# Will this change to a Trainium2 kernel pass its check?

The kernel runs 3 model parts in a row (pythia1b, helium, granmoe) on the 8 cores of one Trainium2 chip. It is written with Tile and Bass and kept as a source tree under src/, which a build step joins into one file. The check builds it, runs it in the instruction-level simulator with the race detector on, and compares the outputs with a reference. The source before the change passes.

## The change

~~~diff
--- a/src/schedule.py
+++ b/src/schedule.py
@@ -68,15 +68,17 @@
         up.tiles(k, s, LATE, (6, 7))
         s.frees(k.mark["scores"], p.q, p.k)
     with Section(k) as s:
-        k.stream.run(s, granmoe_load.cache(k, "v"))
         tables.residual(k, s)
         rotation.spread(k, s)
     rotation.emit(k)
     with Section(k) as s:
         down.tiles(k, s, LATE, EVEN)
     k.x.scatter_parts(p.recv[LATE][0][:], p.part[LATE][0][:])
+    values = granmoe_load.cache(k, "v")
     with Section(k) as s:
-        down.tiles(k, s, LATE, ODD)
+        wait(k.nc.sync, down.tiles(k, s, LATE, ODD[:4]))
+        k.stream.run(s, values[:2])
+        down.tiles(k, s, LATE, ODD[4:])
     k.x.scatter_parts(p.recv[LATE][1][:], p.part[LATE][1][:])
 def late_exchange(k):
     p = k.py
@@ -84,7 +86,10 @@
         up.tiles(k, s, EARLY, (0,))
         wait(k.nc.vector, k.mark["hid", EARLY, 0])
         fold.tile_on_dve(k, s, LATE, 0)
-        up.tiles(k, s, EARLY, (1, 2, 3))
+        up.tiles(k, s, EARLY, (1, 2))
+        wait(k.nc.sync, (k.pe, k.pe.n))
+        k.stream.run(s, granmoe_load.cache(k, "v")[2:])
+        up.tiles(k, s, EARLY, (3,))
         fold.tile_on_dve(k, s, LATE, 1)
         up.tiles(k, s, EARLY, (4,))
     for j in range(2):
@@ -93,9 +98,10 @@
     nc, p = k.nc, k.py
     with Section(k) as s:
         last = [(f, *up.product(k, s, EARLY, f)) for f in (5, 6, 7)]
-        for one in last:
+        for one in last[:2]:
             up.finish(k, s, EARLY, *one)
         gains = helium_norm.gains(k, s, 0)
+        up.finish(k, s, EARLY, *last[2])
         odd_weights(k, s, gains[0], last[-1][-1])
         gains += helium_norm.gains(k, s, 1)
         nc.scalar.preload_act_table(ACT.Sqrt)
@@ -109,7 +115,9 @@
         gate.finish(k, s, made, roots[0])
     rows.send(k, p.late_rows, p.rows[LATE])
     with Section(k) as s:
-        down.tiles(k, s, EARLY, EVEN[:4])
+        down.tiles(k, s, EARLY, EVEN)
+    k.x.scatter_parts(p.recv[EARLY][0][:], p.part[EARLY][0][:])
+    with Section(k) as s:
         helium_down.tiles(k, s, range(8))
     k.x.scatter_parts(k.he.recv[0][:], k.he.part[0][:])
     with Section(k) as s:
@@ -127,24 +135,21 @@
 def granmoe(k):
     p, he = k.py, k.he
     with Section(k) as s:
-        down.tiles(k, s, EARLY, EVEN[4:5])
+        down.tiles(k, s, EARLY, ODD[:1])
         helium_fold.tile(k, s, 0)
     k.x.send(k.gr.y1[:], he.own[0][:, LAST], repeat="R p t -> S p R t")
     k.x.scatter_parts(he.recv[1][:], he.part[1][:])
     with Section(k) as s:
         k.nc.scalar.preload_act_table(ACT.Sqrt)
-        down.tiles(k, s, EARLY, EVEN[5:])
-        down.tiles(k, s, EARLY, ODD[:2])
+        down.tiles(k, s, EARLY, ODD[1:5])
         h, squared = granmoe_norm.rows(k, s)
         root = granmoe_norm.root(k, s, squared)
         there = granmoe_project.emit(k, s, h, root)
-    k.x.scatter_parts(p.recv[EARLY][0][:], p.part[EARLY][0][:])
     with Section(k) as s:
-        down.tiles(k, s, EARLY, ODD[2:3])
+        down.tiles(k, s, EARLY, ODD[5:6])
         new, _ = granmoe_project.turn(k, s, there)
-        down.tiles(k, s, EARLY, ODD[3:4])
+        down.tiles(k, s, EARLY, ODD[6:])
         folded = helium_fold.tile_on_dve(k, s, 1)
-        down.tiles(k, s, EARLY, ODD[4:])
         helium_fold.arrived(k, s)
     k.x.scatter_parts(p.recv[EARLY][1][:], p.part[EARLY][1][:])
     with Section(k) as s:
~~~

## Review

The diff moves the granmoe value-cache loads, the EARLY down tiles and their scatter_parts within src/schedule.py. Which statements, sections and sends stand around the first hunk?

~~~text
$ cat -n src/schedule.py | sed -n '1,80p'
1	from src.common import rows, setup, warm
2	from src.common.exchange import Exchange
3	from src.common.kernel import Kernel
4	from src.common.names import ACT, ENG
5	from src.common.order import Section, wait
6	from src.granmoe import keys, load as granmoe_load, mix as granmoe_mix, norm as granmoe_norm, output, project as granmoe_project
7	from src.granmoe import rotation, scores as granmoe_scores
8	from src.granmoe.plan import Plan as GranmoePlan
9	from src.helium import down as helium_down, fold as helium_fold, gate, load as helium_load, norm as helium_norm
10	from src.helium.config import LAST
11	from src.helium.plan import Plan as HeliumPlan
12	from src.pythia1b import down, fold, load, mix, norm, project, scores, tables, up
13	from src.pythia1b.config import EARLY, LATE
14	from src.pythia1b.plan import Plan as PythiaPlan
15	EVEN, ODD = range(0, 16, 2), range(1, 16, 2)
16	def run(tc, ins, outs):
17	    k = Kernel(tc, ins, outs)
18	    setup.place(k)
19	    k.py, k.he, k.gr = PythiaPlan(k), HeliumPlan(k), GranmoePlan(k)
20	    targets = [*k.py.recv[LATE], *k.py.recv[EARLY], *k.py.y, k.gr.y1, *k.he.recv, k.gr.recv, k.he.rows, *k.py.rows[EARLY]]
21	    with tc.manual_schedule():
22	        setup.early(k)
23	        first_loads(k)
24	        k.x = Exchange(k, [t[:] for t in targets] + [k.py.late_rows[:, :, :, :]], 17)
25	        first_rows(k)
26	        attention_and_late_rows(k)
27	        late_exchange(k)
28	        helium(k)
29	        granmoe(k)
30	        ends(k)
31	        k.x.close()
32	    k.arena.close()
33	def first_loads(k):
34	    with Section(k) as s:
35	        load.rows(k, s)
36	        k.nc.scalar.preload_act_table(ACT.Sqrt)
37	        k.stream.batch(s, k.small[5], load.angles(k) + granmoe_load.angles(k), k.nc.scalar)
38	        k.stream.batch(s, k.small[0], k.vectors[0].loads(), k.nc.sync)
39	        k.stream.batch(s, k.small[1], k.vectors[1].loads(), k.nc.sync)
40	        wait(k.nc.gpsimd, k.mark["x", 2])
41	        s.frees(k.pool.up(k.nc.gpsimd.memset(k.py.seen[:], 0.0)), k.py.seen)
42	def first_rows(k):
43	    load.own_columns(k)
44	    with Section(k) as s:
45	        for name, marks in zip(("w_k", "w_q", "w_v"), (k.stream.run(s, w) for w in load.projections(k))):
46	            for i, mark in enumerate(marks):
47	                k.mark[name, i] = mark
48	        k.stream.run(s, load.weights(k))
49	        vectors, more = norm.emit(k, s)
50	        project.emit(k, s, vectors, more)
51	def attention_and_late_rows(k):
52	    p = k.py
53	    with Section(k) as s:
54	        k.stream.run(s, helium_load.gate_up(k, 0))
55	        rest = scores.emit(k, s)
56	        up.tiles(k, s, LATE, (0,))
57	        project.turn_values(k, s)
58	        for one in rest:
59	            scores.divide(k, s, *one)
60	        up.tiles(k, s, LATE, (1, 2))
61	        mix.turn(k, s, LATE)
62	        up.tiles(k, s, LATE, (3,))
63	        mix.values(k, s, LATE)
64	        up.tiles(k, s, LATE, (4,))
65	        mix.turn(k, s, EARLY)
66	        up.tiles(k, s, LATE, (5,))
67	        mix.values(k, s, EARLY)
68	        up.tiles(k, s, LATE, (6, 7))
69	        s.frees(k.mark["scores"], p.q, p.k)
70	    with Section(k) as s:
71	        k.stream.run(s, granmoe_load.cache(k, "v"))
72	        tables.residual(k, s)
73	        rotation.spread(k, s)
74	    rotation.emit(k)
75	    with Section(k) as s:
76	        down.tiles(k, s, LATE, EVEN)
77	    k.x.scatter_parts(p.recv[LATE][0][:], p.part[LATE][0][:])
78	    with Section(k) as s:
79	        down.tiles(k, s, LATE, ODD)
80	    k.x.scatter_parts(p.recv[LATE][1][:], p.part[LATE][1][:])
~~~

Lines 51-80 show the v cache streamed at line 71 before rotation, with late down tiles in two sections after it; first_rows and the exchange stand before. Next come the other hunks of the diff: which sends, folds, norm gains and down tiles follow in late_exchange, helium and granmoe, and in which order?

~~~text
$ cat -n src/schedule.py | sed -n '81,160p'
81	def late_exchange(k):
82	    p = k.py
83	    with Section(k) as s:
84	        up.tiles(k, s, EARLY, (0,))
85	        wait(k.nc.vector, k.mark["hid", EARLY, 0])
86	        fold.tile_on_dve(k, s, LATE, 0)
87	        up.tiles(k, s, EARLY, (1, 2, 3))
88	        fold.tile_on_dve(k, s, LATE, 1)
89	        up.tiles(k, s, EARLY, (4,))
90	    for j in range(2):
91	        k.x.gather_tiles(p.y[j][:], p.own[LATE][j][:])
92	def helium(k):
93	    nc, p = k.nc, k.py
94	    with Section(k) as s:
95	        last = [(f, *up.product(k, s, EARLY, f)) for f in (5, 6, 7)]
96	        for one in last:
97	            up.finish(k, s, EARLY, *one)
98	        gains = helium_norm.gains(k, s, 0)
99	        odd_weights(k, s, gains[0], last[-1][-1])
100	        gains += helium_norm.gains(k, s, 1)
101	        nc.scalar.preload_act_table(ACT.Sqrt)
102	        wait(nc.scalar, last[-1][-1])
103	        total = helium_norm.squares(k, s)
104	        roots = []
105	        made = gate.products(k, s, gains, {
106	            6: lambda _: rows.turn(k, s, p.own[LATE], (0, 1), p.rows[LATE], p.rows[LATE][:, :, 0]),
107	            10: lambda _: roots.append(helium_norm.root(k, s, total)),
108	        })
109	        gate.finish(k, s, made, roots[0])
110	    rows.send(k, p.late_rows, p.rows[LATE])
111	    with Section(k) as s:
112	        down.tiles(k, s, EARLY, EVEN[:4])
113	        helium_down.tiles(k, s, range(8))
114	    k.x.scatter_parts(k.he.recv[0][:], k.he.part[0][:])
115	    with Section(k) as s:
116	        helium_down.tiles(k, s, range(8, 16))
117	        output.zeros(k, s)
118	def odd_weights(k, s, here, up_done):
119	    wait(k.nc.sync, here)
120	    marks = k.stream.run(s, helium_load.gate_up(k, 1))
121	    for half in range(2):
122	        k.mark["weights", 8 + 4 * half] = marks[2 * half:2 * half + 2]
123	    k.stream.run(s, helium_load.down(k) + granmoe_load.output(k))
124	    wait(k.nc.gpsimd, up_done)
125	    wait(k.nc.sync, keys.pad(k, s))
126	    k.stream.run(s, granmoe_load.cache(k, "k") + granmoe_load.projections(k))
127	def granmoe(k):
128	    p, he = k.py, k.he
129	    with Section(k) as s:
130	        down.tiles(k, s, EARLY, EVEN[4:5])
131	        helium_fold.tile(k, s, 0)
132	    k.x.send(k.gr.y1[:], he.own[0][:, LAST], repeat="R p t -> S p R t")
133	    k.x.scatter_parts(he.recv[1][:], he.part[1][:])
134	    with Section(k) as s:
135	        k.nc.scalar.preload_act_table(ACT.Sqrt)
136	        down.tiles(k, s, EARLY, EVEN[5:])
137	        down.tiles(k, s, EARLY, ODD[:2])
138	        h, squared = granmoe_norm.rows(k, s)
139	        root = granmoe_norm.root(k, s, squared)
140	        there = granmoe_project.emit(k, s, h, root)
141	    k.x.scatter_parts(p.recv[EARLY][0][:], p.part[EARLY][0][:])
142	    with Section(k) as s:
143	        down.tiles(k, s, EARLY, ODD[2:3])
144	        new, _ = granmoe_project.turn(k, s, there)
145	        down.tiles(k, s, EARLY, ODD[3:4])
146	        folded = helium_fold.tile_on_dve(k, s, 1)
147	        down.tiles(k, s, EARLY, ODD[4:])
148	        helium_fold.arrived(k, s)
149	    k.x.scatter_parts(p.recv[EARLY][1][:], p.part[EARLY][1][:])
150	    with Section(k) as s:
151	        rows.turn(k, s, he.own, (0, 1), he.rows, he.rows[:, :, :, 0], folded)
152	        folded = fold.tile(k, s, EARLY, 0)
153	    rows.send_tiles(k, he.rows)
154	    with Section(k) as s:
155	        turned = keys.pairs(k, s, range(12))
156	        wait(k.nc.sync, turned[5])
157	        rows.turn(k, s, p.own[EARLY], (0,), p.rows[EARLY][0], p.rows[EARLY][0][:, :, 0], folded)
158	        there = granmoe_scores.emit(k, s, turned)
159	        folded = fold.tile(k, s, EARLY, 1)
160	        there = granmoe_mix.turn(k, s, there)
~~~

Lines 92-100 and 118-126 show odd_weights making sync wait for gains[0] and gpsimd for the mark of the last up product; the diff puts the third up.finish after the first gains. From those calls: which tiles do up.product and up.finish read, write and free, on which engines, and what guards each weight tile?

~~~text
$ cat -n src/pythia1b/up.py | sed -n '1,50p'
1	from src.common import matmul
2	from src.common.names import ACT, ALU, P
3	from src.common.order import wait
4	from src.pythia1b import norm
5	from src.pythia1b.config import HALF, K, LATE, columns
6	def product(k, s, half, f):
7	    p = k.py
8	    bank = k.banks.next(s)
9	    first = columns(half).start
10	    n = HALF + 2 if half == LATE else HALF
11	    pairs = [(p.w_up[c // 4][:, c % 4, f * P:(f + 1) * P], p.hm[:, c, first:first + n]) for c in range(K)]
12	    done = matmul.group(k, bank, bank.f[:, 0:n], pairs)
13	    s.frees(done, p.hm, *p.w_up)
14	    return bank, done
15	def finish(k, s, half, f, bank, done):
16	    nc, p = k.nc, k.py
17	    pre, kept, m = p.pre[f % 4], p.folded[:, 6 + f, :], None
18	    if half == LATE:
19	        wait(nc.vector, done)
20	        m = k.dve.up(nc.vector.tensor_tensor(out=kept, in0=bank.f[:, HALF:HALF + 2], in1=p.up_bias[:, f, :], op=ALU.add))
21	        s.frees(m, p.up_bias)
22	    m = norm.centre(k, bank, done, HALF, columns(half), pre, kept[:, 0:1], m, k.mark.get(("pre", f % 4)))
23	    wait(nc.scalar, m)
24	    there = k.act.up(nc.scalar.activation(out=p.hid[half][f][:], in_=pre[:], func=ACT.Gelu_apprx_tanh, bias=kept[:, 1:2], scale=1.0))
25	    k.mark["hid", half, f] = k.mark["pre", f % 4] = there
26	    s.frees(there, p.hid[half][f], pre, p.folded)
27	    s.frees(m, p.mean, p.root, p.folded)
28	def tiles(k, s, half, which):
29	    for f in which:
30	        finish(k, s, half, f, *product(k, s, half, f))
~~~

Lines 6-27 of up.py show product freeing p.hm and p.w_up at the matmul mark, finish reading p.pre and p.folded and writing p.hid. The possible hazards are pre, mean, root or folded bytes shared with helium_norm's gains, and banks or cache bytes reused early. Where are these tiles placed?

~~~text
$ grep -rnE 'arena|\.root\b|\.mean\b|\.folded\b|\.pre\b|w_up\b|\bover|gains' src/pythia1b/plan.py
5:        a = k.arena.place
14:        self.w_up = [a("mlp", 8192 * (1 + i), f"w_up{i}", [P, 4, 1024], BF, (0, 6)) for i in range(4)]
22:        self.mean = a("part", 6144, "mean_bc", [P, ROWS], F32, (2, 8))
23:        self.root = a("part", 7680, "root_bc", [P, ROWS], F32, (2, 8))
25:        self.pre = [a("part", 9216 + 768 * i, f"pre{i}", [P, HALF], F32, (3, 8)) for i in range(4)]
26:        self.folded = a("const", 1632, "folded", [P, 14, 2], F32, (2, 6))
~~~

The helium plan decides what gains overwrite. Which tiles does HeliumPlan place, at what offsets, and do they lie on bytes that pythia's mean, root, pre or folded tiles still hold?

~~~text
$ cat -n src/helium/plan.py | sed -n '1,50p'
1	from src.common.names import BF, F32, P
2	from src.helium.config import FF, ROWS, UNITS
3	class Plan:
4	    def __init__(self, k):
5	        a = k.arena.place
6	        self.w_gate = [a("early", 28160 * j, f"w_gate{j}", [P, 8, UNITS], BF, (3, 8)) for j in range(2)]
7	        self.w_up = [a("early", 28160 * j + 14080, f"h_w_up{j}", [P, 8, UNITS], BF, (3, 8)) for j in range(2)]
8	        self.w_down = [a("mlp", 8192 * (1 + i), f"h_w_down{i}", [P, 2, 2048], BF, (8, 9)) for i in range(3)]
9	        self.w_down.append(a("mlp", 32768, "h_w_down3", [P, 1, 2048], BF, (8, 9)))
10	        self.g = [a("early", 56320 + 768 * i, f"g{i}", [P, ROWS], F32, (8, 8)) for i in range(2)]
11	        self.u = [a("early", 57856 + 768 * i, f"u{i}", [P, ROWS], F32, (8, 8)) for i in range(2)]
12	        self.root = a("early", 59392, "root", [P, ROWS], F32, (8, 8))
13	        self.sq = [a("hm", 9216 + 1536 * i, f"sq{i}", [P, 4, ROWS], BF, (8, 8)) for i in range(2)]
14	        self.acc = [a("small", at, f"h_acc{i}", [P, 2, ROWS], F32, (8, 8)) for i, at in enumerate((9472, 1408))]
15	        self.sums = a("small", 11008, "h_sums", [P, ROWS], BF, (8, 8))
16	        self.seen = a("small", 9472, "h_seen", [1, 16], BF, (10, 10))
17	        self.h = [a("part", 3072 * j, f"h{j}", [P, 8, ROWS], BF, (8, 8)) for j in range(2)]
18	        self.hid = [a("hid", 384 * f, f"h_hid{f}", [P, ROWS], BF, (8, 9)) for f in range(len(FF))]
19	        self.part = [a("part", 6144 + 3072 * j, f"h_part{j}", [P, 8, ROWS], BF, (9, 10)) for j in range(2)]
20	        self.recv = [a("late", 3072 * j, f"h_recv{j}", [P, 8, ROWS], BF, (9, 11)) for j in range(2)]
21	        self.own = [a("small", 7680 + 384 * j, f"h_own{j}", [P, ROWS], BF, (10, 11)) for j in range(2)]
22	        self.rows = a("mlp", 8192, "h_rows", [96, 2, 2, 8, P], BF, (10, 11))
~~~

HeliumPlan lines 8-9 put h_w_down at mlp 8192 onward, where grep shows pythia w_up at 8192 times 1+i; the h tiles lie in part 0-6143, below mean. Hazard: odd_weights overwrites w_up that product 7 reads. On which engine does gains compute, and what does it wait for and return?

~~~text
$ cat -n src/helium/norm.py | sed -n '1,50p'
1	from src.common import rms, setup
2	from src.common.names import ACT, ALU
3	from src.common.order import wait
4	from src.helium.config import EPS, K, ROWS
5	def gains(k, s, j):
6	    nc, p = k.nc, k.he
7	    marks = [k.dve.up(nc.vector.tensor_scalar_mul(p.h[j][:, r, :], k.py.y[j][:, r, :], k.col("helium_g_m", 2 * r + j))) for r in range(8)]
8	    s.frees(marks[-1], k.py.y[j])
9	    return marks
10	def squares(k, s):
11	    nc, p = k.nc, k.he
12	    read, total = [None, None], None
13	    for c in range(4):
14	        j, r = divmod(4 * c, 8)
15	        sq, acc = p.sq[c % 2], p.acc[min(c, 1)]
16	        wait(nc.scalar, read[c % 2])
17	        there = k.act.up(nc.scalar.activation(out=sq[:], in_=k.py.y[j][:, r:r + 4, :], func=ACT.Square))
18	        s.frees(there, k.py.y[j])
19	        wait(nc.vector, there, total)
20	        read[c % 2] = total = k.dve.up(nc.vector.tensor_tensor(out=acc[:], in0=sq[:, 0:2, :], in1=sq[:, 2:4, :], op=ALU.add))
21	        if c:
22	            total = k.dve.up(nc.vector.tensor_tensor(out=p.acc[0][:], in0=p.acc[0][:], in1=acc[:], op=ALU.add), after=total)
23	    total = k.dve.up(nc.vector.tensor_tensor(out=p.sums[:], in0=p.acc[0][:, 0, :], in1=p.acc[0][:, 1, :], op=ALU.add), after=total)
24	    s.frees(total, *p.sq, *p.acc)
25	    return total
26	def root(k, s, total):
27	    p = k.he
28	    bank = k.banks.next(s)
29	    done = rms.add_squares(k, bank.f[:, 0:ROWS], [p.sums[:]], True, True, bank.free, total)
30	    s.frees(done, p.sums)
31	    there = rms.inverse_root(k, bank, done, bank.f[:, 0:ROWS], p.root[:], 128 * K, setup.eps_column(k, EPS), ACT.Silu)
32	    s.frees(there, p.root)
33	    return there
~~~

The w_up overlap needs the rule for waits: Section's frees from up.product line 13 may or may not reach the loads. How do Section, s.frees, wait and the mark helpers order a later writer after a reader of the old tile?

~~~text
$ cat -n src/common/order.py | sed -n '1,70p'
1	class Count:
2	    def __init__(self, tc, name):
3	        self.name, self.sem = name, tc.alloc_semaphore(name)
4	        self.n = 0
5	        self.entry = 0
6	        self.seen = {}
7	    def up(self, inst, after=None, by=1):
8	        if after is not None and after[1] > after[0].entry:
9	            inst.wait_op(after[0].sem, after[1] - after[0].entry, "sem-ge")
10	        inst.then_inc(self.sem, by)
11	        self.n += by
12	        return self, self.n
13	def flat(marks):
14	    for mark in marks:
15	        if isinstance(mark, list):
16	            yield from flat(mark)
17	        elif mark is not None:
18	            yield mark
19	def wait(engine, *marks):
20	    for mark in flat(marks):
21	        count, value = mark
22	        if value > count.entry and value > count.seen.get(engine, 0):
23	            engine.wait_ge(count.sem, value - count.entry)
24	            count.seen[engine] = value
25	class Section:
26	    def __init__(self, k):
27	        self.k, self.done, self.last, self.constants = k, {}, {}, {}
28	    def __enter__(self):
29	        for count in self.k.counts:
30	            count.entry = count.n
31	            count.seen = {}
32	        self.guard = self.k.tc.tile_critical(done=self.done)
33	        self.guard.__enter__()
34	        self.banks = {}
35	        self.k.section = self
36	        return self
37	    def frees(self, mark, *tensors):
38	        count, value = mark
39	        assert value > count.entry, "a mark from before this section"
40	        for t in tensors:
41	            before = self.last.get((t.name, count.name))
42	            self.last[t.name, count.name] = (count, max(value, before[1] if before else 0), t)
43	    def __exit__(self, *exc):
44	        if exc[0] is None:
45	            for bank in self.banks.values():
46	                for mark in flat([bank.free]):
47	                    if mark[1] > mark[0].entry:
48	                        self.frees(mark, bank.tensor)
49	            for count, value, t in self.last.values():
50	                self.done.setdefault((count.sem, value - count.entry), []).append(t[:])
51	            for count in self.k.counts:
52	                if count.n > count.entry:
53	                    self.done.setdefault((count.sem, count.n - count.entry), [])
54	            if self.done:
55	                self.done[next(iter(self.done))].extend(t[:] for t in self.constants.values())
56	            self.k.section = None
57	        return self.guard.__exit__(*exc)
~~~

The stream loads decide which semaphore or queue carries each write, and where cache v lands is still open. In src, where are stream.run and the class of stream, and where are the v cache tiles and the w_down tiles placed?

~~~text
$ grep -rnE 'class Stream|def run\(|def batch\(|def cache|def down|self\.v\b|self\.cache|gr\.v|\"mlp\"|\"v\"|mark\[\"weights|mark\[.*\"v' src
src/schedule.py:16:def run(tc, ins, outs):
src/schedule.py:71:        k.stream.run(s, granmoe_load.cache(k, "v"))
src/schedule.py:122:        k.mark["weights", 8 + 4 * half] = marks[2 * half:2 * half + 2]
src/common/arena.py:7:    "mlp": 73728,
src/common/stream.py:3:class Stream:
src/common/stream.py:17:    def batch(self, s, count, loads, queue):
src/common/stream.py:22:    def run(self, s, loads):
src/pythia1b/mix.py:27:        done = matmul.group(k, bank, bank.f[:, 0:HALF], pairs, k.mark["pt", half], k.mark["values"])
src/pythia1b/project.py:47:    k.mark["values"] = there
src/pythia1b/plan.py:13:        self.w_o = a("mlp", 0, "w_o", [P, 2, 2048], BF, (0, 10))
src/pythia1b/plan.py:14:        self.w_up = [a("mlp", 8192 * (1 + i), f"w_up{i}", [P, 4, 1024], BF, (0, 6)) for i in range(4)]
src/pythia1b/plan.py:15:        self.w_down = [a("mlp", 8192 * (5 + i), f"w_down{i}", [P, 2, 2048], BF, (0, 10)) for i in range(4)]
src/pythia1b/plan.py:38:        self.v = a("att", 8448, "v", [P, 3, 256], BF, (2, 4))
src/pythia1b/plan.py:47:        self.recv[0] = [a(*at, f"recv0{j}", [P, 8, HALF], BF, life) for j, (at, life) in enumerate(((("att", 2304), (7, 11)), (("mlp", 24576), (10, 11))))]
src/pythia1b/plan.py:52:        self.rows = [[a("mlp", 16384 + 4096 * j, f"rows0{j}", [Q, 2, 8, P], BF, (10, 11)) for j in range(2)], a("small", 8448, "rows1", [Q, 2, 1, 256], BF, (6, 11))]
src/granmoe/plan.py:13:        self.w_o = a("mlp", 36864, "g_w_o", [P, 1024], BF, (8, 10))
src/granmoe/plan.py:15:        self.v = [a("att", 5376 + 3072 * j, f"g_v{j}", [P, 24, 64], BF, (5, 10)) for j in range(3)]
src/granmoe/load.py:13:def cache(k, which):
src/granmoe/load.py:14:    tensors = k.gr.keys if which == "k" else k.gr.v
src/helium/gate.py:22:    wait(nc.tensor, *gains[K - LAST:], k.mark["weights", K - LAST])
src/helium/plan.py:8:        self.w_down = [a("mlp", 8192 * (1 + i), f"h_w_down{i}", [P, 2, 2048], BF, (8, 9)) for i in range(3)]
src/helium/plan.py:9:        self.w_down.append(a("mlp", 32768, "h_w_down3", [P, 1, 2048], BF, (8, 9)))
src/helium/plan.py:22:        self.rows = a("mlp", 8192, "h_rows", [96, 2, 2, 8, P], BF, (10, 11))
src/helium/load.py:7:def down(k):
~~~

Norm.py line 7 shows gains are DVE products over y and h marked by k.dve; order.py shows frees act only at section exit. So sync waiting on gains[0] no longer follows product 7. Open: does Stream.run add a wait, or use another queue, before the h_w_down writes?

~~~text
$ cat -n src/common/stream.py | sed -n '1,50p'
1	from src.common.order import Count, wait
2	LANES = 8
3	class Stream:
4	    def __init__(self, k):
5	        self.nc = k.nc
6	        self.lanes = [Count(k.tc, f"lane{i}") for i in range(LANES)]
7	        self.last = [None] * LANES
8	        self.turn = 0
9	    def load(self, s, tensor, dst, src, queue=None):
10	        i = self.turn % LANES
11	        self.turn += 1
12	        queue = queue or self.nc.sync
13	        wait(queue, self.last[i])
14	        self.last[i] = self.lanes[i].up(queue.dma_start(out=dst, in_=src), by=16)
15	        s.frees(self.last[i], tensor)
16	        return self.last[i]
17	    def batch(self, s, count, loads, queue):
18	        for _, dst, src in loads:
19	            mark = count.up(queue.dma_start(out=dst, in_=src), by=16)
20	        s.frees(mark, *(tensor for tensor, _, _ in loads))
21	        return mark
22	    def run(self, s, loads):
23	        return [self.load(s, tensor, dst, src) for tensor, dst, src in loads]
~~~

Gains run on vector; the mark that lets vector pass must be known. In src/pythia1b, where does norm.centre wait for the product mark, on which engine does it compute, and where are pythia down tiles' results returned?

~~~text
$ grep -rnE 'def centre|def tiles|wait\(.*done|after=done|return (there|m|done|mark|last)|k\.dve\.up|part\[.*\] = |self\.part|self\.hid|self\.recv' src/pythia1b
src/pythia1b/down.py:14:    return done
src/pythia1b/down.py:15:def tiles(k, s, half, which, engine=None):
src/pythia1b/down.py:20:    return done
src/pythia1b/norm.py:8:        m = k.dve.up(nc.vector.bn_stats(out=p.stats[:, i, c, :], in_=p.x[i][:, 512 * c:512 * c + 512]))
src/pythia1b/norm.py:9:    return k.dve.up(nc.vector.bn_aggr(out=p.var[:, i, :], in_=p.stats[:, i]), after=m)
src/pythia1b/norm.py:17:    return m
src/pythia1b/norm.py:26:    return done
src/pythia1b/norm.py:39:                more = k.dve.up(dve.tensor_copy(out=t[:, :, ROWS:], in_=cols), after=vectors)
src/pythia1b/norm.py:51:    k.dve.up(nc.vector.tensor_scalar_mul(p.mv[:, 1, 0:2], p.var[:, :, 0], -1.0), after=first)
src/pythia1b/norm.py:52:    m = k.dve.up(nc.vector.reciprocal(out=p.mv[:, 0, :], in_=p.mv[:, 0, :]), after=rooted)
src/pythia1b/norm.py:53:    m = k.dve.up(nc.vector.tensor_copy(out=p.split[:, :, 0, :], in_=p.mv[:]), after=m)
src/pythia1b/norm.py:54:    m = k.dve.up(nc.vector.tensor_tensor(out=p.split[:, :, 1, :], in0=p.mv[:], in1=p.split[:, :, 0, :], op=ALU.subtract), after=m)
src/pythia1b/norm.py:56:    return m
src/pythia1b/norm.py:71:    return marks
src/pythia1b/norm.py:72:def centre(k, bank, done, n, rows, tmp, weight, *marks):
src/pythia1b/norm.py:74:    wait(nc.vector, done, *marks)
src/pythia1b/norm.py:75:    bank.free = m = k.dve.up(nc.vector.scalar_tensor_tensor(out=tmp[:, 0:n], in0=p.mean[:, rows], scalar=weight, in1=bank.f[:, 0:n], op0=ALU.mult, op1=ALU.add))
src/pythia1b/norm.py:76:    return k.dve.up(nc.vector.tensor_tensor(out=tmp[:, 0:n], in0=tmp[:, 0:n], in1=p.root[:, rows], op=ALU.mult), after=m)
src/pythia1b/tables.py:14:    return there
src/pythia1b/tables.py:17:    m = k.dve.up(k.nc.vector.memset(p.up_bias[:], 0.0))
src/pythia1b/tables.py:18:    there = k.dve.up(k.nc.vector.tensor_copy(out=p.up_bias[:, :, 1], in_=setup.columns(k, "pythia1b_b_up", 8)), after=m)
src/pythia1b/tables.py:29:        there = k.dve.up(nc.vector.tensor_tensor(out=p.bias[:, j:j + 1], in0=k.col("pythia1b_b_o", j), in1=k.col("pythia1b_b_down", j), op=ALU.add))
src/pythia1b/project.py:14:    return k.dve.up(nc.vector.tensor_scalar_mul(out[:, c, ALL], p.xt[:, c, :], k.col(name, c)))
src/pythia1b/project.py:29:    wait(nc.vector, done, k.mark.get(("tmp", slot % 2)))
src/pythia1b/project.py:30:    summed = k.dve.up(nc.vector.tensor_scalar(out=column, in0=bank.f[:, ROWS + 1:ROWS + 2], scalar1=bias, scalar2=scale, op0=ALU.add, op1=ALU.mult))
src/pythia1b/project.py:38:    return there
src/pythia1b/plan.py:44:        self.hid = [[a("hid", 3072 * (1 - h) + 384 * f, f"hid{h}{f}", [P, HALF], BF, (4, 5) if h else (6, 10)) for f in range(FF_TILES)] for h in range(2)]
src/pythia1b/plan.py:45:        self.part = [[a("part", 3072 * j, f"part{h}{j}", [P, 8, HALF], BF, (5, 6) if h else (9, 11)) for j in range(2)] for h in range(2)]
src/pythia1b/plan.py:46:        self.recv = [None, [a("late", 3072 * j, f"recv1{j}", [P, 8, HALF], BF, (0, 6)) for j in range(2)]]
src/pythia1b/plan.py:47:        self.recv[0] = [a(*at, f"recv0{j}", [P, 8, HALF], BF, life) for j, (at, life) in enumerate(((("att", 2304), (7, 11)), (("mlp", 24576), (10, 11))))]
src/pythia1b/fold.py:10:    m = k.dve.up(nc.vector.tensor_tensor(out=acc[:, 0, :], in0=acc[:, 0, :], in1=acc[:, 1, :], op=ALU.add), after=m)
src/pythia1b/fold.py:11:    there = k.dve.up(nc.vector.scalar_tensor_tensor(out=out[:], in0=acc[:, 0, :], scalar=p.bias[:, j:j + 1], in1=p.xct[:, j, columns(half)], op0=ALU.add, op1=ALU.add), after=m)
src/pythia1b/fold.py:15:    return there
src/pythia1b/fold.py:24:    return there
src/pythia1b/up.py:19:        wait(nc.vector, done)
src/pythia1b/up.py:20:        m = k.dve.up(nc.vector.tensor_tensor(out=kept, in0=bank.f[:, HALF:HALF + 2], in1=p.up_bias[:, f, :], op=ALU.add))
src/pythia1b/up.py:28:def tiles(k, s, half, which):
src/pythia1b/rotary.py:14:    bank.free = k.dve.up(nc.vector.tensor_tensor(out=p.turn[:, 1, :], in0=bank.f[0:TURNED, 0:ROWS], in1=p.sin[:], op=ALU.mult))
~~~

Grep gave g_v at att 5376 with life (5,10); the loads that the change slices are built in granmoe/load.py line 13. Is cache free of side effects, and which tiles do its loads write?

~~~text
$ cat -n src/granmoe/load.py | sed -n '1,40p'
1	from src.common.names import P
2	from src.granmoe.config import TILES
3	def tiles(ap):
4	    return ap.rearrange("(k p) n -> p k n", p=P)
5	def angles(k):
6	    t = k.gr.angle_row
7	    return [(t, t[:, 32 * i:32 * i + 32], k.ins[name][0:1, :]) for i, name in enumerate(("granmoe_cos", "granmoe_sin"))]
8	def projections(k):
9	    p = k.gr
10	    return [(p.w_q, p.w_q[:], tiles(k.ins["granmoe_w_q"][:, :])),
11	            (p.w_kv, p.w_kv[:, :, 0:64], tiles(k.ins["granmoe_w_k"][:, :])),
12	            (p.w_kv, p.w_kv[:, :, 64:128], tiles(k.ins["granmoe_w_v"][:, :]))]
13	def cache(k, which):
14	    tensors = k.gr.keys if which == "k" else k.gr.v
15	    src = k.ins[f"granmoe_{which}_past"]
16	    return [(tensors[j], tensors[j][0:n], src[:, 0, P * j:P * j + n, :].rearrange("b p e -> p b e")) for j, n in TILES]
17	def output(k):
18	    return [(k.gr.w_o, k.gr.w_o[:], k.ins["granmoe_w_o"][:, :])]
~~~

The third hazard is the earlier EARLY scatter and its part tile. Pythia plan lines 13-15 and 47 place w_down and recv; where do the part tiles, hid and recv of each half lie?

~~~text
$ cat -n src/pythia1b/plan.py | sed -n '1,60p'
1	from src.common.names import BF, F32, P
2	from src.pythia1b.config import FF_TILES, HALF, K, Q, ROWS
3	class Plan:
4	    def __init__(self, k):
5	        a = k.arena.place
6	        self.w_k = a("early", 0, "w_k", [P, K, 256], BF, (0, 2))
7	        self.w_q = a("early", 8192, "w_q", [P, K, 256], BF, (0, 2))
8	        self.w_v = a("early", 16384, "w_v", [P, K, 256], BF, (0, 2))
9	        self.x = [a("early", 24576 + 4096 * i, f"x{i}", [P, 2048], BF, (0, 1)) for i in range(3)]
10	        self.xt = a("early", 36864, "xt", [P, K, ROWS], BF, (1, 2))
11	        self.ha = a("early", 49152, "ha", [P, K, ROWS + 2], BF, (1, 2))
12	        self.hm = a("hm", 0, "hm", [P, K, ROWS + 2], BF, (1, 6))
13	        self.w_o = a("mlp", 0, "w_o", [P, 2, 2048], BF, (0, 10))
14	        self.w_up = [a("mlp", 8192 * (1 + i), f"w_up{i}", [P, 4, 1024], BF, (0, 6)) for i in range(4)]
15	        self.w_down = [a("mlp", 8192 * (5 + i), f"w_down{i}", [P, 2, 2048], BF, (0, 10)) for i in range(4)]
16	        self.stats = a("att", 14208, "stats", [P, 2, 4, 6], F32, (1, 2))
17	        self.sums = a("att", 14400, "sums", [P, 2], F32, (1, 2))
18	        self.junk = a("att", 5376, "junk", [P, 2048], BF, (1, 1))
19	        self.mv = a("att", 14496, "mv", [P, 2, 3], F32, (1, 2))
20	        self.var = a("att", 14528, "var", [P, 2, 2], F32, (1, 2))
21	        self.split = a("att", 14560, "split", [P, 2, 2, 3], BF, (1, 2))
22	        self.mean = a("part", 6144, "mean_bc", [P, ROWS], F32, (2, 8))
23	        self.root = a("part", 7680, "root_bc", [P, ROWS], F32, (2, 8))
24	        self.tmp = [a("part", 9216 + 1536 * i, f"tmp{i}", [P, ROWS], F32, (2, 2)) for i in range(2)]
25	        self.pre = [a("part", 9216 + 768 * i, f"pre{i}", [P, HALF], F32, (3, 8)) for i in range(4)]
26	        self.folded = a("const", 1632, "folded", [P, 14, 2], F32, (2, 6))
27	        self.up_bias = a("const", 1760, "up_bias", [P, FF_TILES, 2], F32, (2, 6))
28	        self.soft = a("const", 1536, "soft", [Q, 4, 4], F32, (3, 4))
29	        self.bias = a("const", 1600, "bias_od", [P, 2], F32, (0, 11))
30	        self.xc = a("att", 2304, "xc", [P, 3, 256], BF, (1, 6))
31	        self.angle_rows = a("att", 1536, "angle_rows", [Q, 2, P], BF, (0, 1))
32	        self.angles = a("part", 2048, "angles", [Q, 4, 4, 32], BF, (0, 2))
33	        self.xct = a("att", 0, "xct", [P, 2, ROWS], BF, (0, 11))
34	        self.cos = a("att", 3840, "cos", [64, ROWS], BF, (0, 2))
35	        self.sin = a("att", 4608, "sin", [64, ROWS], BF, (0, 2))
36	        self.k = a("att", 5376, "k", [P, 2, ROWS], BF, (2, 4))
37	        self.q = a("att", 6912, "q", [P, 2, ROWS], BF, (2, 4))
38	        self.v = a("att", 8448, "v", [P, 3, 256], BF, (2, 4))
39	        self.vt = a("part", 0, "vt", [P, 2, ROWS], BF, (2, 4))
40	        self.turn = a("att", 9984, "turn", [64, 2, ROWS], F32, (2, 2))
41	        self.p = [a("att", 9984 + 768 * i, f"p{i}", [Q, ROWS], BF, (3, 4)) for i in range(4)]
42	        self.pt = [a("att", 3840, "pt_early", [P, 2, HALF], BF, (4, 4)), a("att", 13056, "pt_late", [P, 3, HALF], BF, (4, 4))]
43	        self.mix = [a("att", 1536, "mix_early", [P, 2, HALF], BF, (4, 10)), a("att", 4608, "mix_late", [P, 2, HALF], BF, (4, 5))]
44	        self.hid = [[a("hid", 3072 * (1 - h) + 384 * f, f"hid{h}{f}", [P, HALF], BF, (4, 5) if h else (6, 10)) for f in range(FF_TILES)] for h in range(2)]
45	        self.part = [[a("part", 3072 * j, f"part{h}{j}", [P, 8, HALF], BF, (5, 6) if h else (9, 11)) for j in range(2)] for h in range(2)]
46	        self.recv = [None, [a("late", 3072 * j, f"recv1{j}", [P, 8, HALF], BF, (0, 6)) for j in range(2)]]
47	        self.recv[0] = [a(*at, f"recv0{j}", [P, 8, HALF], BF, life) for j, (at, life) in enumerate(((("att", 2304), (7, 11)), (("mlp", 24576), (10, 11))))]
48	        self.y = [a("late", 6144 + 3072 * j, f"y{j}", [P, 8, HALF], BF, (0, 10)) for j in range(2)]
49	        self.own = [[a("small", 6144 + 768 * (1 - h) + 384 * j, f"own{h}{j}", [P, HALF], BF, (5, 11)) for j in range(2)] for h in range(2)]
50	        self.seen = a("const", 1824, "seen", [1, 16], BF, (0, 1))
51	        self.acc = [a("early", 29824, "acc0", [P, 4, HALF], F32, (10, 10)), a("early", 56320, "acc1", [P, 4, HALF], F32, (6, 6))]
52	        self.rows = [[a("mlp", 16384 + 4096 * j, f"rows0{j}", [Q, 2, 8, P], BF, (10, 11)) for j in range(2)], a("small", 8448, "rows1", [Q, 2, 1, 256], BF, (6, 11))]
53	        self.late_rows = k.nc.dram_tensor("late_rows", [Q, 2, 8, 256], BF)
~~~

Stream.py lines 9-16 show loads go to sync and wait for the previous load of the same lane; plan line 14 gives w_up life (0,6), line 8 of the helium plan h_w_down (8,9). Cache returns a pure list. The bodies of helium/load.py, exchange.py and down.py were not read. Does the check report the unordered h_w_down write against product 7?

## Verdict

1. The change puts up.finish of tile 7 after helium_norm.gains(k, s, 0), inside the section of products 5, 6 and 7.
2. Memory: w_up lies at mlp 8192*(1+i) (pythia1b/plan.py 14), and h_w_down at mlp 8192*(1+i) for i 0-2 and at 32768 (helium/plan.py 8-9). Product 7 reads all four w_up tiles (up.py 11).
3. Before: centre for tile 7 made vector wait for product 7 (pythia1b/norm.py 74). Gains followed on vector (helium/norm.py 7), so sync's wait for gains[0] (schedule.py 119) covered product 7.
4. Now vector has waited for products 5 and 6, but not for product 7, when gains[0] is marked. Stream waits only for earlier loads of a lane (stream.py 13), frees act at section exit (order.py 45-50), and the up_done wait is on gpsimd after the down loads are issued (schedule.py 123-124). Those lines order nothing between product 7's reads and the h_w_down writes: the race should fire.
5. The v loads: g_v at att 5376-14591 with life (5,10); pythia k, q, v there end at 4; the list is pure (load.py 13-16). Likely safe.
6. The earlier EARLY scatter: recv0[0] at att 2304 lives from 7, after xc ends at 6. Exchange order and down.py bodies were not read and stay open, weighed as lesser.
7. Step 4 weighs most: a data race.

Forecast: data race.

## The check

~~~text
tile_stack_pythia1b_helium_granmoe.py: 49 modules, 1522 lines
E   concourse.bass_interp.WorkerRaceCondition: Worker process crashed during simulation: 1 (exit code 1), 2 (exit code 1), 3 (exit code 1), 4 (exit code 1), 5 (exit code 1), 6 (exit code 1), 7 (exit code 1), 8 (exit code 1)
E   Worker 1 raised bass_rust.RaceCondition: Single-core race (core 0)
E   WRITE(timed_kernel/h_w_down0_198) without proper synchronization with prior op READ(timed_kernel/w_up0_113) which is PE instruction #655, but this WRITE is only synchronized with PE instructions through #654. The current op is SDMA packets on HWDGE queue of SP (qSPDynamicHW) engines 0,1,2,3,4,5,6,7,8,9,10,11,12,13,14,15 (#44 on engine 0).
E   Prior Instruction I-1589 :  PE Matmult wait:S[act]>=48 out=[dt.float32@bank3_set:[[512, 128], [1, 192]]] in=[dt.bfloat16@timed_kernel/hm_111_set:[[6176, 128], [1, 192]], dt.bfloat16@timed_kernel/w_up0_113_set+896:[[4096, 128], [1, 128]]] start_tensor_calc=True stop_tensor_calc=False tile_size=(128, 128) tile_position=(0, 0)  layer=timed_kernel
E   Current Instruction I-1633 :  SP DMACopy wait:S[pe]>=64 out=[dt.bfloat16@timed_kernel/h_w_down0_198_set:[[4096, 128], [2048, 2], [1, 2048]]] in=[dt.bfloat16@helium_w_down_set:[[2048, 128], [262144, 2], [1, 2048]]] queue=qSPDynamicHW mode=Copy oob_is_err=True cce_op=AluOpType.bypass single_packet=False ant_dge_precooked=True  update:S[lane0]+=16 layer=timed_kernel
E   Prior READ AP: PhysicalAccessPattern(ap=[[4096, 128], [1, 128]], offset=896, dtype=dt.bfloat16, dynamic_ap_info=None, memref='timed_kernel/w_up0_113', memsetref='timed_kernel/w_up0_113_set', shape_register=None, bass_ap=None)
E   Current WRITE AP: PhysicalAccessPattern(ap=[[4096, 128], [2048, 2], [1, 2048]], offset=0, dtype=dt.bfloat16, dynamic_ap_info=None, memref='timed_kernel/h_w_down0_198', memsetref='timed_kernel/h_w_down0_198_set', shape_register=None, bass_ap=None)
E   Shadow view of prior READ:771
E   Shadow view of current WRITE:1254
E   Prior Instruction Traceback:
E     File "test_sim_stack_pythia1b_helium_granmoe.py", line 1161, in test_tile_stack_pythia1b_helium_granmoe
E       _rtest()
E     File "test_sim_stack_pythia1b_helium_granmoe.py", line 867, in test_tile_stack_pythia1b_helium_granmoe
E       _ret = tile_stack_pythia1b_helium_granmoe_kernel(tc, ins, outs)
E     File "src/main.py:15, in tile_stack_pythia1b_helium_granmoe_kernel
E       schedule__run(tc, ins, outs)
E     File "src/schedule.py:28, in schedule__run
E       schedule__helium(k)
E     File "src/schedule.py:100, in schedule__helium
E       last = [(f, *pythia1b_up__product(k, s, pythia1b_config__EARLY, f)) for f in (5, 6, 7)]
E     File "src/pythia1b/up.py:12, in pythia1b_up__product
E       done = common_matmul__group(k, bank, bank.f[:, 0:n], pairs)
E     File "src/common/matmul.py:7, in common_matmul__group
E       inst = nc.tensor.matmul(out, lhsT=left, rhs=right, start=i == 0, stop=i == last)
E   Current Instruction Traceback:
E     File "test_sim_stack_pythia1b_helium_granmoe.py", line 1161, in test_tile_stack_pythia1b_helium_granmoe
E       _rtest()
E     File "test_sim_stack_pythia1b_helium_granmoe.py", line 867, in test_tile_stack_pythia1b_helium_granmoe
E       _ret = tile_stack_pythia1b_helium_granmoe_kernel(tc, ins, outs)
E     File "src/main.py:15, in tile_stack_pythia1b_helium_granmoe_kernel
E       schedule__run(tc, ins, outs)
E     File "src/schedule.py:28, in schedule__run
E       schedule__helium(k)
E     File "src/schedule.py:105, in schedule__helium
E       schedule__odd_weights(k, s, gains[0], last[-1][-1])
E     File "src/schedule.py:131, in schedule__odd_weights
E       k.stream.run(s, helium_load__down(k) + granmoe_load__output(k))
E     File "src/common/stream.py:23, in run
E       return [self.load(s, tensor, dst, src) for tensor, dst, src in loads]
E     File "src/common/stream.py:14, in load
E       self.last[i] = self.lanes[i].up(queue.dma_start(out=dst, in_=src), by=16)
E   caused by RuntimeError: in instruction I-1633: OpDebugInfo(OpDebugInfoData { op_name: None, tensorizer_id: None, filename: Some("tile_stack_pythia1b_helium_granmoe.py"), lineno: Some(187), bass_funcname: Some("common_stream__Stream.load"), kernel_name: Some("test_tile_stack_pythia1b_helium_granmoe:timed_kernel"), 
E   (The other workers' errors are in this exception's `raised`, and on stderr.)
1 failed
~~~

## Finding the cause

The check reports the h_w_down0 write unordered with PE read of w_up0 at offset 896, tile 7 of product; schedule.py lines 118-123 of the source issue that load after gains[0]. The exchange order was left open. Does Exchange depend on the order in which scatters are issued?

~~~text
$ cat -n src/common/exchange.py | sed -n '1,80p'
1	from concourse import bass
2	from concourse.replica_groups import get_cc_xor_peer_info
3	from src.common.names import CORES, ENG
4	ALL = [list(range(CORES))]
5	ARMS = 128
6	class Exchange:
7	    def __init__(self, k, targets, slots):
8	        self.k = k
9	        self.guard = k.tc.collective(replica_groups=ALL, shared_outs=targets, sems=slots)
10	        self.cc = self.guard.__enter__()
11	        self.slot = 0
12	    def close(self):
13	        self.guard.__exit__(None, None, None)
14	    def send(self, dst, src, **pattern):
15	        sem = self.cc.sems[self.slot]
16	        self.slot += 1
17	        inc = self.cc.remote_dma_broadcast_einops(dst, src, remote_sem=sem, **pattern)
18	        self.cc.wait_inc(sem, inc, acquire=[dst])
19	    def scatter_parts(self, dst, src):
20	        self.send(dst, src, rearrange="R p S t -> S p R t")
21	    def gather_tiles(self, dst, src):
22	        self.send(dst, src, repeat="R p t -> S p R t")
23	    def send_home(self, whole, pairs):
24	        sem = self.cc.sems[self.slot]
25	        self.slot += 1
26	        for arm in self.k.tc.SwitchCoreId([ENG.Pool], n=ARMS):
27	            rank = arm.logical % CORES
28	            if rank:
29	                peer = get_cc_xor_peer_info(arm.logical, rank)
30	                to = dict(rid=peer.peer_routing_id, pnc=peer.peer_pid, write_sem=sem.sem)
31	                pieces = [([bass.Src(src)], [bass.Dst(dst, **to)]) for dst, src in pairs(rank)]
32	                self.cc.remote_dma_fused([bass.RemoteDMATransfer(dma_engine_mask=peer.peer_dma_mask, pieces=pieces)])
33	            else:
34	                masks = (get_cc_xor_peer_info(arm.logical + r, r).peer_dma_mask for r in range(1, CORES))
35	                self.cc.wait_inc(sem, sum(mask.bit_count() for mask in masks), acquire=[whole])
36	    def at_home(self, *engines):
37	        for arm in self.k.tc.SwitchCoreId(engines, n=ARMS):
38	            if arm.logical % CORES == 0:
39	                yield
~~~

Down.py lines 14-20 return done, which the changed wait on sync uses. On which engine are the marks of down.tiles counted, and do they free hid, w_down and part?

~~~text
$ cat -n src/pythia1b/down.py | sed -n '1,30p'
1	from src.common import evacuate, matmul
2	from src.common.names import P
3	from src.pythia1b.config import FF_TILES, HALF, HEAD_TILES
4	def tile(k, s, half, d, engine):
5	    nc, p = k.nc, k.py
6	    bank = k.banks.next(s)
7	    cols = slice(d * P, (d + 1) * P)
8	    pairs = [(p.w_o[:, m, cols], p.mix[half][:, m, :]) for m in range(HEAD_TILES)]
9	    pairs += [(p.w_down[f // 2][:, f % 2, cols], p.hid[half][f][:]) for f in range(FF_TILES)]
10	    done = matmul.group(k, bank, bank.f[:, 0:HALF], pairs)
11	    there = evacuate.copy(k, engine or (nc.scalar if d // 2 % 2 else nc.vector), bank, done, p.part[half][d % 2][:, d // 2, :], bank.f[:, 0:HALF])
12	    s.frees(there, p.part[half][d % 2])
13	    k.mark["down"] = there
14	    return done
15	def tiles(k, s, half, which, engine=None):
16	    p = k.py
17	    for d in which:
18	        done = tile(k, s, half, d, engine)
19	    s.frees(done, p.w_o, *p.w_down, p.mix[half], *p.hid[half])
20	    return done
~~~

The race lies in odd_weights, whose numbering has moved by the change. What do the lines of helium and odd_weights in the changed schedule.py now read, and where is up_done waited for?

~~~text
$ cat -n src/schedule.py | sed -n '96,160p'
96	        k.x.gather_tiles(p.y[j][:], p.own[LATE][j][:])
97	def helium(k):
98	    nc, p = k.nc, k.py
99	    with Section(k) as s:
100	        last = [(f, *up.product(k, s, EARLY, f)) for f in (5, 6, 7)]
101	        for one in last[:2]:
102	            up.finish(k, s, EARLY, *one)
103	        gains = helium_norm.gains(k, s, 0)
104	        up.finish(k, s, EARLY, *last[2])
105	        odd_weights(k, s, gains[0], last[-1][-1])
106	        gains += helium_norm.gains(k, s, 1)
107	        nc.scalar.preload_act_table(ACT.Sqrt)
108	        wait(nc.scalar, last[-1][-1])
109	        total = helium_norm.squares(k, s)
110	        roots = []
111	        made = gate.products(k, s, gains, {
112	            6: lambda _: rows.turn(k, s, p.own[LATE], (0, 1), p.rows[LATE], p.rows[LATE][:, :, 0]),
113	            10: lambda _: roots.append(helium_norm.root(k, s, total)),
114	        })
115	        gate.finish(k, s, made, roots[0])
116	    rows.send(k, p.late_rows, p.rows[LATE])
117	    with Section(k) as s:
118	        down.tiles(k, s, EARLY, EVEN)
119	    k.x.scatter_parts(p.recv[EARLY][0][:], p.part[EARLY][0][:])
120	    with Section(k) as s:
121	        helium_down.tiles(k, s, range(8))
122	    k.x.scatter_parts(k.he.recv[0][:], k.he.part[0][:])
123	    with Section(k) as s:
124	        helium_down.tiles(k, s, range(8, 16))
125	        output.zeros(k, s)
126	def odd_weights(k, s, here, up_done):
127	    wait(k.nc.sync, here)
128	    marks = k.stream.run(s, helium_load.gate_up(k, 1))
129	    for half in range(2):
130	        k.mark["weights", 8 + 4 * half] = marks[2 * half:2 * half + 2]
131	    k.stream.run(s, helium_load.down(k) + granmoe_load.output(k))
132	    wait(k.nc.gpsimd, up_done)
133	    wait(k.nc.sync, keys.pad(k, s))
134	    k.stream.run(s, granmoe_load.cache(k, "k") + granmoe_load.projections(k))
135	def granmoe(k):
136	    p, he = k.py, k.he
137	    with Section(k) as s:
138	        down.tiles(k, s, EARLY, ODD[:1])
139	        helium_fold.tile(k, s, 0)
140	    k.x.send(k.gr.y1[:], he.own[0][:, LAST], repeat="R p t -> S p R t")
141	    k.x.scatter_parts(he.recv[1][:], he.part[1][:])
142	    with Section(k) as s:
143	        k.nc.scalar.preload_act_table(ACT.Sqrt)
144	        down.tiles(k, s, EARLY, ODD[1:5])
145	        h, squared = granmoe_norm.rows(k, s)
146	        root = granmoe_norm.root(k, s, squared)
147	        there = granmoe_project.emit(k, s, h, root)
148	    with Section(k) as s:
149	        down.tiles(k, s, EARLY, ODD[5:6])
150	        new, _ = granmoe_project.turn(k, s, there)
151	        down.tiles(k, s, EARLY, ODD[6:])
152	        folded = helium_fold.tile_on_dve(k, s, 1)
153	        helium_fold.arrived(k, s)
154	    k.x.scatter_parts(p.recv[EARLY][1][:], p.part[EARLY][1][:])
155	    with Section(k) as s:
156	        rows.turn(k, s, he.own, (0, 1), he.rows, he.rows[:, :, :, 0], folded)
157	        folded = fold.tile(k, s, EARLY, 0)
158	    rows.send_tiles(k, he.rows)
159	    with Section(k) as s:
160	        turned = keys.pairs(k, s, range(12))
~~~

The race message names the DMA of helium_load.down, whose list was not read. In helium/load.py, what do gate_up and down return, and into which tensors do their loads write?

~~~text
$ grep -rnE . src/helium/load.py
1:from src.common.names import P
2:def tiles(ap):
3:    return ap.rearrange("(k p) n -> p k n", p=P)
4:def gate_up(k, j):
5:    both = ((k.he.w_gate[j], "helium_w_gate"), (k.he.w_up[j], "helium_w_up"))
6:    return [(t, t[:, r:r + 4, :], k.ins[name][:, :].rearrange("(r j p) n -> j p r n", j=2, p=P)[j, :, r:r + 4, :]) for r in (0, 4) for t, name in both]
7:def down(k):
8:    p, w = k.he, k.ins["helium_w_down"]
9:    loads = [(p.w_down[i], p.w_down[i][:], tiles(w[256 * i:256 * i + 256, :])) for i in range(3)]
10:    return loads + [(p.w_down[3], p.w_down[3][0:112, 0, :], w[768:880, :])]
~~~

Exchange.py gives slots by issue order, the same on each core, and down.py returns a matmul mark, so neither shows a new hazard. Helium/load.py lines 7-10 confirm that down's loads write the h_w_down tiles; schedule.py lines 128-131 issue them after those of gate_up, on sync (stream.py line 12). Does a wait on up_done between these two loads cure the race?

The message names the h_w_down0 DMA on SP, ordered with PE through instruction 654, against PE 655, a matmul that reads w_up0 at offset 896, the columns of tile 7 (up.py line 11). h_w_down0 and w_up0 both lie at mlp 8192. In the changed schedule.py line 127 sync waits for gains[0], and line 131 then issues the load. Gains run on vector, and the change moved up.finish of tile 7 from before gains to line 104, so vector has waited for products 5 and 6, but not for product 7, (pythia1b/norm.py line 74) when gains[0] is marked. The up_done wait at line 132 is on gpsimd and reaches sync through keys.pad only after the h_w_down loads. The move of up.finish set it off.

~~~diff
--- a/src/schedule.py
+++ b/src/schedule.py
@@ -128,6 +128,7 @@
     marks = k.stream.run(s, helium_load.gate_up(k, 1))
     for half in range(2):
         k.mark["weights", 8 + 4 * half] = marks[2 * half:2 * half + 2]
+    wait(k.nc.sync, up_done)
     k.stream.run(s, helium_load.down(k) + granmoe_load.output(k))
     wait(k.nc.gpsimd, up_done)
     wait(k.nc.sync, keys.pad(k, s))
~~~

The check should pass: sync now waits for the product 7 mark before the h_w_down and g_w_o loads, while the gate and up weights still start after gains[0]. Another report is possible from the moved scatter or the moved v loads, but that is less likely.

~~~text
tile_stack_pythia1b_helium_granmoe.py: 49 modules, 1523 lines
Relative error of output 0 in the simulator: 3.685e-03
Relative error of output 1 in the simulator: 4.546e-03
Relative error of output 2 in the simulator: 4.608e-03
1 passed
~~~

## Why

In src/schedule.py the change moves up.finish for EARLY tile 7 behind helium_norm.gains(k, s, 0). In odd_weights, sync waits for gains[0] and later issues the h_w_down loads. h_w_down0 and w_up0 both lie at mlp 8192, and product 7 reads w_up0. Before the change, vector waited for product 7 in norm.centre ahead of gains, so gains[0] implied it; afterwards gains[0] implied the products only through 6. The race detector reported the h_w_down0 write, ordered through PE instruction 654, against the w_up0 read at PE 655. With wait(k.nc.sync, up_done) added before those loads and the rest of the change kept, the check passed.

In these versions, the h_w_down loads held when sync's waits covered product 7, through gains[0] or through up_done, and the h_w_down0 load raced when gains[0] covered the products only through 6.

Read before the verdict: src/schedule.py:1-80, src/schedule.py:81-160, src/pythia1b/up.py:1-50, src/helium/plan.py:1-50, src/helium/norm.py:1-50, src/common/order.py:1-70, src/common/stream.py:1-50, src/granmoe/load.py:1-40, src/pythia1b/plan.py:1-60.
